# Will this change to a Trainium2 kernel pass its check?

The kernel runs 3 model parts in a row (dino, conformer, roberta) on the 8 cores of one Trainium2 chip. It is written with Tile and Bass and kept as a source tree under src/, which a build step joins into one file. The check builds it, runs it in the instruction-level simulator with the race detector on, and compares the outputs with a reference. The source before the change passes.

## The change

~~~diff
--- a/src/conformer/config.py
+++ b/src/conformer/config.py
@@ -10,7 +10,7 @@
 Q_SCALE = 0.088388348
 COLS = ((0, 512), (512, 384), (896, 128))
 HALO_TILES = ((0, 2), (2, 4), (4, 6), (6, 8))
-OUT_GROUPS = ((0, 512), (512, 512))
+OUT_GROUPS = ((0, 256), (256, 256), (512, 512))
 QUERY_STEPS = ((0,), (1,), (2,), (3, 4), (5, 6, 7))
 def input_shard_spec():
     die = ("core_b", "hbm")
--- a/src/conformer/layer.py
+++ b/src/conformer/layer.py
@@ -101,11 +101,11 @@
     rstd, invert = root_sqrt(nc, c.work, var, c.const.eps[EPS][:])
     for i, (lo, n) in enumerate(OUT_GROUPS):
         cols = slice(lo, lo + n)
-        t = c.ph.tile([P, n], F32, name=f"fin{i}", tag="fin", bufs=2)
-        centred_multiply(nc, t[:], x[:, cols], mean, gain[:, cols])
+        t = c.ph.tile([P, D // 2], F32, name=f"fin{i}", tag="fin", bufs=2)[:, 0:n]
+        centred_multiply(nc, t, x[:, cols], mean, gain[:, cols])
         if not i:
             invert()
-        scaled_add(nc, own[:, cols], t[:], rstd, bias[:, cols])
+        scaled_add(nc, own[:, cols], t, rstd, bias[:, cols])
         c.ex.to_pair(f"next{i}", (theirs[:, cols], own[:, cols]), sent="out_sent")
     for i, (lo, n) in enumerate(OUT_GROUPS):
         c.x_there = c.ex.arrives(f"next{i}", theirs[:, lo : lo + n])
--- a/src/roberta/start.py
+++ b/src/roberta/start.py
@@ -19,13 +19,17 @@
     for t in k.negm_tiles:
         nc.vector.memset(t[:], 0.0)
     k.warm_bank(8)
-def input_T(k, X, g):
-    ps = k.x_ps[X, g] = k.bank([P, 4, P], BF16)
-    for j in range(4):
-        k.transpose(ps[:, j, :], k.x_in[:, X, feat(1, 4 * g + j)], k.const.ident[:])
-def input_T_copy(k, X, g, on_act):
-    copy(k.nc, k.x_T[:, 4 * g : 4 * g + 4, half(X)], k.x_ps[X, g][:], on_act)
-    k.release(k.x_ps[X, g])
+def _input_tiles(n):
+    return range(2 * n, 2 * n + 2) if n < 4 else range(4 * (n - 4), 4 * (n - 4) + 4)
+def input_T(k, X, n):
+    kks = _input_tiles(n)
+    ps = k.x_ps[X, n] = k.bank([P, len(kks), P], BF16)
+    for j, kk in enumerate(kks):
+        k.transpose(ps[:, j, :], k.x_in[:, X, feat(1, kk)], k.const.ident[:])
+def input_T_copy(k, X, n, on_act):
+    kks = _input_tiles(n)
+    copy(k.nc, k.x_T[:, kks[0] : kks[-1] + 1, half(X)], k.x_ps[X, n][:], on_act)
+    k.release(k.x_ps[X, n])
 def bias_columns(k):
     _selector(k)
     k.params.turn(k.params.qkv)
--- a/src/roberta/steps.py
+++ b/src/roberta/steps.py
@@ -72,7 +72,8 @@
             "t": lambda: norm.transpose(n),
         }[kind]()
 FIRST = """
-    TA0 cA0@a kA0 kA1 TA1 cA1 columns kA2 kA3 KeA0@a KeA1 qA0 qA1 TB0 cB0 TB1 cB1@a qA2 qA3 QeA0@a QeA1
+    TA0 cA0@a TA1 cA1@a kA0 kA1 TA2 cA2@a TA3 cA3 columns kA2 kA3 KeA0@a KeA1 qA0 qA1 TB4 cB4 TB5 cB5@a qA2 qA3 QeA0@a
+    QeA1
     kB0 kB1 kB2 kB3 KeB0@a KeB1 qB0 qB1 qB2 qB3 QeB1@a QeB0@a SA1 MA1 SA0 VA0 VB0 VA1 VB1 VB2 mTA1 MA0 mTA0 mcA0 SB0 MB0
     STA0 PA0 mcA1@a VB3 VA2 VA3 VeA@a STA1 PA1 SB1 VeB PVA0 DA0 mTB0 mcB0 rsA PVA1 xTA0 xcA0@a STB0 PB0 RA1 DA1
     xTA1 xcA1 RA0 OA10 OA11 uA1@a OA0 OA1 uA0@a MB1 mTB1 mcB1 PVB0 STB1 PB1 DB0 xTB0 xcB0@a rsB aA1 z2 PVB1 DB1
~~~

## Review

The change splits OUT_GROUPS into three groups and splits the first roberta input transposes of half A into pairs. Where are OUT_GROUPS, input_T, x_ps, the "fin" tag and the "next" exchanges named in src/?

~~~text
$ grep -rnE 'OUT_GROUPS|input_T|x_ps|"fin"|next\{|out_sent|x_there|_input_tiles|FIRST\b' src
src/main.py:49:        roberta_stages.begin(roberta, conformer.x_next, conformer.x_there)
src/dino/config.py:26:V_FIRST = 2
src/dino/units.py:5:from src.dino.config import CHUNKS, E, H, NT, RING, TH, TL, UB, VW, V_FIRST, chunk_at
src/dino/units.py:45:        self.v_job = {(t, h): 0 for t in range(V_FIRST) for h in range(H)}
src/dino/attention.py:4:from src.dino.config import BIAS_V01, BIAS_V2, COL_V, E, G, H, HD, KT, NC, NT, RING, T, TG, TL, UB, VW, V_FIRST
src/dino/attention.py:98:        for t in range(V_FIRST, NT):
src/roberta/norm.py:53:    k.fin[X] = k.at("res").tile([P, D], BF16, name="fin", tag="res")
src/roberta/layer.py:7:from src.roberta.steps import ATTENTION, FIRST, LayerSteps
src/roberta/layer.py:47:            steps(FIRST)
src/roberta/start.py:22:def input_T(k, X, g):
src/roberta/start.py:23:    ps = k.x_ps[X, g] = k.bank([P, 4, P], BF16)
src/roberta/start.py:26:def input_T_copy(k, X, g, on_act):
src/roberta/start.py:27:    copy(k.nc, k.x_T[:, 4 * g : 4 * g + 4, half(X)], k.x_ps[X, g][:], on_act)
src/roberta/start.py:28:    k.release(k.x_ps[X, g])
src/roberta/plan.py:40:        self.u, self.res, self.fin, self.x_ps = {}, {}, {}, {}
src/roberta/steps.py:6:from src.roberta.start import bias_columns, input_T, input_T_copy, norm_columns, start_residual
src/roberta/steps.py:32:            "T": lambda: input_T(k, X, n),
src/roberta/steps.py:33:            "c": lambda: input_T_copy(k, X, n, on_act),
src/roberta/steps.py:74:FIRST = """
src/conformer/config.py:13:OUT_GROUPS = ((0, 512), (512, 512))
src/conformer/layer.py:7:from src.conformer.config import D, EPS, NT, OUT_GROUPS, TAPS
src/conformer/layer.py:102:    for i, (lo, n) in enumerate(OUT_GROUPS):
src/conformer/layer.py:104:        t = c.ph.tile([P, n], F32, name=f"fin{i}", tag="fin", bufs=2)
src/conformer/layer.py:109:        c.ex.to_pair(f"next{i}", (theirs[:, cols], own[:, cols]), sent="out_sent")
src/conformer/layer.py:110:    for i, (lo, n) in enumerate(OUT_GROUPS):
src/conformer/layer.py:111:        c.x_there = c.ex.arrives(f"next{i}", theirs[:, lo : lo + n])
src/conformer/layer.py:113:    c.y.send("out", "out_sent", (rows, own))
src/conformer/layer.py:115:    c.ex.leaves("out_sent", c.x_next[:], stop=True)
src/conformer/plan.py:7:from src.conformer.config import D, HALO_TILES, NT, OUT_GROUPS, QUERY_STEPS
src/conformer/plan.py:42:    *_mlp("f2"), *(f"halo{g}" for g in range(len(HALO_TILES))), *(f"next{i}" for i in range(len(OUT_GROUPS))),
src/conformer/plan.py:43:    "out", "out_sent",
~~~

The grep listed conformer/plan.py lines 42 and 43 as the place where names next0 onwards and out_sent are declared. How does the plan make those names?

~~~text
$ cat -n src/conformer/plan.py | sed -n '1,80p'
1	import concourse.bass as bass
2	from src.common.arena import bank_rows, rows
3	from src.common.exchange import Block
4	from src.common.names import CORES, F32, P
5	from src.common.program import Layer
6	from src.common.stream import Load, k_tiles
7	from src.conformer.config import D, HALO_TILES, NT, OUT_GROUPS, QUERY_STEPS
8	from src.dino.plan import LAST_SEMS
9	TILE = 2 * D
10	WEIGHT = NT * TILE
11	STAGES = ("conformer.begin", "conformer.mlp1", "conformer.attention", "conformer.conv", "conformer.mlp2")
12	REGIONS = rows(
13	    "conformer",
14	    ("recv", 2560, 8192, "dino.down", "attention"),
15	    ("const", 10752, 3328, "dino.down", "mlp2"),
16	    ("keep", 15968, 6 * TILE, "mlp1", "mlp2"),
17	    ("up", 28256, WEIGHT, "dino.down", "mlp2"),
18	    ("down", 44640, WEIGHT, "dino.down", "mlp2"),
19	    ("vectors", 61024, 4096, "dino.down", "mlp2"),
20	    ("part", 65120, 3 * TILE, "dino.down", "mlp2"),
21	    ("mlp1", 81248, 14336, "mlp1", "mlp1"),
22	    ("attention", 72032, 32256, "attention", "attention"),
23	    ("conv", 72032, 8320, "conv", "conv"),
24	    ("mlp2", 72032, 18432, "mlp2", "mlp2"),
25	    ("h", 106592, 4 * TILE, "dino.down", "mlp2"),
26	    ("k", 114784, WEIGHT, "dino.down", "conv"),
27	    ("q", 131168, WEIGHT, "dino.down", "conv"),
28	    ("v", 147552, WEIGHT, "dino.down", "conv"),
29	    ("work", 163936, 5152, "dino.down", "mlp2", 3),
30	    ("hid0", 169088, TILE, "begin", "mlp1"),
31	    ("handover.x", 169088, 2 * TILE, "conv", "roberta.first"),
32	    ("pick", 173728, 1792, "dino.down", "mlp2"),
33	    ("o", 175936, WEIGHT, "mlp1", "attention"),
34	    ("diag", 192320, 9 * TILE, "mlp1", "conv"),
35	)
36	def _mlp(name):
37	    return [*(f"{name}_{what}" for what in ("h1", "h2", "h3", "p", "p10", "p11", "sent"))]
38	EARLY_BLOCK = Block(
39	    *_mlp("f1"), *(f"q{i}" for i in range(len(QUERY_STEPS))), "k", "v", *(f"mix{s}" for s in range(1, CORES)), *LAST_SEMS
40	)
41	LATE_BLOCK = Block(
42	    *_mlp("f2"), *(f"halo{g}" for g in range(len(HALO_TILES))), *(f"next{i}" for i in range(len(OUT_GROUPS))),
43	    "out", "out_sent",
44	)
45	BANKS = bank_rows(
46	    "conformer", ("one", 0, 4, "begin", "mlp2", 4), ("up0", 4, 2, "begin", "begin"), ("two", 4, 4, "mlp1", "mlp2", 2)
47	)
48	class Conformer(Layer):
49	    def psum1(self, name, dtype=F32):
50	        return self.at("one").tile([P, 512 if dtype == F32 else 1024], dtype, name=name, tag="one")
51	    def psum2(self, name):
52	        return self.at("two").tile([P, 1024], F32, name=name, tag="two")
53	    def w(self, name, k, cols):
54	        return self.weight(name, k // 2)[:, k % 2, cols]
55	    def vec(self, name, i=0, n=1):
56	        return next(block for block in self.columns if name in block.names)(name, i, n)
57	def up_of(w, key):
58	    for k in range(NT):
59	        yield Load((key, k), ("conformer.up", k * TILE), [P, D], [(lambda t: t[:], w[k * P : (k + 1) * P, :])])
60	def loads(c):
61	    w = {name: ap[:, :] for name, ap in c.ins.items() if name.startswith("w_")}
62	    def heads(i):
63	        def piece(s):
64	            def src():
65	                head = (c.program.index("sync").rank + s) % CORES
66	                return w["w_o"][bass.ds(head * P, P), :]
67	            return lambda t: t[:, s % 4, :], src
68	        return Load(("o", i), ("conformer.o", i * WEIGHT // 2), [P, 4, D], [piece(s) for s in range(4 * i, 4 * i + 4)])
69	    def square(name, key, region):
70	        for i in range(NT // 2):
71	            place = (f"conformer.{region}", 2 * i * TILE)
72	            yield Load((key, i), place, [P, 2, D], k_tiles(w[name], 2, 2 * i, 2))
73	    yield from up_of(w["w_f1up"], "f1up")
74	    yield from square("w_f1down", "f1down", "down")
75	    yield from square("w_k", "k", "k")
76	    yield from square("w_q", "q", "q")
77	    yield heads(0)
78	    yield from square("w_v", "v", "v")
79	    yield heads(1)
80	    for i, region in enumerate(("conformer.q", "conformer.k")):
~~~

The grep showed that steps.py lines 32 and 33 map the kinds T and c to input_T and input_T_copy. Which steps follow the copies in FIRST?

~~~text
$ cat -n src/roberta/steps.py | sed -n '1,80p'
1	from src.common.names import ACTF
2	from src.common.steps import Steps
3	from src.roberta.attention import Attention
4	from src.roberta.ffn import Ffn
5	from src.roberta.norm import Norm
6	from src.roberta.start import bias_columns, input_T, input_T_copy, norm_columns, start_residual
7	TABLES = {"exp": ACTF.Exp, "gelu": ACTF.Gelu_apprx_tanh, "sqrt": ACTF.Sqrt}
8	class LayerSteps(Steps):
9	    def __init__(self, k, layer, prev):
10	        self.k, self.layer, self.prev = k, layer, prev
11	        self.att, self.ffn = Attention(k, layer), Ffn(k, layer)
12	        self.norms = {}
13	    def norm(self, site, X):
14	        if (site, X) not in self.norms:
15	            self.norms[site, X] = Norm(self.k, site, self.layer, X)
16	        return self.norms[site, X]
17	    def ffn_side(self):
18	        return self if self.ffn.started or self.prev is None else self.prev
19	    def step(self, kind, X, n, engine):
20	        k, att, ffn, on_act = self.k, self.att, self.ffn, engine == "a"
21	        if kind in TABLES:
22	            return k.nc.scalar.preload_act_table(TABLES[kind])
23	        if kind in ("columns", "normcolumns"):
24	            return (bias_columns if kind == "columns" else norm_columns)(k)
25	        if kind in ("a", "g", "n", "t", "e", "r", "fa", "fz", "fc", "fg", "fn", "ft", "fe", "fr"):
26	            site = int(kind[0] == "f")
27	            owner = self.ffn_side() if site else self
28	            return self.norm_step(owner.norm(site, X), kind[-1], n, on_act, engine)
29	        return {
30	            "w": lambda: k.burst(n, after=k.last_pe),
31	            "z": lambda: k.warm_bank(n),
32	            "T": lambda: input_T(k, X, n),
33	            "c": lambda: input_T_copy(k, X, n, on_act),
34	            "k": lambda: att.qk_piece("w_k", X, n),
35	            "q": lambda: att.qk_piece("w_q", X, n),
36	            "rs": lambda: start_residual(k, X),
37	            "V": lambda: att.v_mm(X, (2 * n, 2 * n + 1)),
38	            "Ve": lambda: att.v_evac(X, on_act),
39	            "K": lambda: att.qk_mm("w_k", X, (n,)),
40	            "Q": lambda: att.qk_mm("w_q", X, (n,)),
41	            "Ke": lambda: att.qk_evac("w_k", X, n, on_act),
42	            "Qe": lambda: att.qk_evac("w_q", X, n, on_act),
43	            "S": lambda: att.scores(X, n),
44	            "M": lambda: att.row_max(X, n),
45	            "mT": lambda: att.max_T(X, n),
46	            "mc": lambda: att.max_T_evac(X, n, on_act),
47	            "ST": lambda: att.probs_mm(X, n),
48	            "P": lambda: att.probs_exp(X, n),
49	            "PV": lambda: att.values(X, n),
50	            "D": lambda: att.divide(X, n),
51	            "xT": lambda: att.mix_T(X, n),
52	            "xc": lambda: att.mix_T_evac(X, n, on_act),
53	            "R": lambda: att.o_residual(X, n),
54	            "O": lambda: att.o_mm(X, n // 10, n % 10),
55	            "u": lambda: att.o_send(X, n, on_act),
56	            "up": lambda: ffn.up_first(X),
57	            "y": lambda: ffn.up_second(X, n),
58	            "ge": lambda: ffn.gelu_four(X, *divmod(n, 4)),
59	            "dn": lambda: ffn.down_mm(X, n // 10, range(4 * (n % 10), 4 * (n % 10) + 4)),
60	            "DN": lambda: ffn.down_both(X, range(4 * n, 4 * n + 4)),
61	            "fu": lambda: self.ffn_side().ffn.down_send(X, n),
62	        }[kind]()
63	    def norm_step(self, norm, kind, n, on_act, engine):
64	        return {
65	            "e": lambda: norm.evacuate(n, on_act),
66	            "r": lambda: norm.residual(self.k.nc.gpsimd if engine == "p" else self.k.nc.vector),
67	            "a": lambda: norm.add(n),
68	            "z": lambda: norm.sum(n),
69	            "c": lambda: norm.count(n),
70	            "g": lambda: norm.aggregate_last() if on_act else norm.aggregate(engine == "p"),
71	            "n": lambda: norm.normalize(n),
72	            "t": lambda: norm.transpose(n),
73	        }[kind]()
74	FIRST = """
75	    TA0 cA0@a kA0 kA1 TA1 cA1 columns kA2 kA3 KeA0@a KeA1 qA0 qA1 TB0 cB0 TB1 cB1@a qA2 qA3 QeA0@a QeA1
76	    kB0 kB1 kB2 kB3 KeB0@a KeB1 qB0 qB1 qB2 qB3 QeB1@a QeB0@a SA1 MA1 SA0 VA0 VB0 VA1 VB1 VB2 mTA1 MA0 mTA0 mcA0 SB0 MB0
77	    STA0 PA0 mcA1@a VB3 VA2 VA3 VeA@a STA1 PA1 SB1 VeB PVA0 DA0 mTB0 mcB0 rsA PVA1 xTA0 xcA0@a STB0 PB0 RA1 DA1
78	    xTA1 xcA1 RA0 OA10 OA11 uA1@a OA0 OA1 uA0@a MB1 mTB1 mcB1 PVB0 STB1 PB1 DB0 xTB0 xcB0@a rsB aA1 z2 PVB1 DB1
79	    RB1 z1 w14 normcolumns z1 xTB1 xcB1@a OB10 OB11 uB1@a RB0 OB0 OB1 uB0@a gelu aA0 gA nA0 tA0 nA1 tA1 eA4@a tA2 eA0 eA6
80	    eA1 eA7 eA2 eA3 upA eA5@a yA0 yA1 yA2 geA4 geA5 geA6 geA0 geA1 geA7 yA3 geA12 geA8 geA9 geA2 geA3 geA13
~~~

The diff and plan.py showed the tail loop, LATE_BLOCK sized by OUT_GROUPS and sends counted on out_sent. The hazards are the semaphore count of LATE_BLOCK, the out_sent count, arrival waits before x_in reads, fin slot reuse and bank order. How do to_pair, arrives and leaves in src/common/exchange.py count?

~~~text
$ cat -n src/common/exchange.py | sed -n '1,80p'
1	import contextlib
2	from collections import Counter, defaultdict
3	from dataclasses import dataclass
4	import concourse.bass as bass
5	from src.common.cores import ALL_ENGINES, arms, route, route_to_pair
6	from src.common.names import CORES, ENG, GROUPS
7	class Block:
8	    def __init__(self, *sems):
9	        self.sems = [*sems]
10	        assert len(set(sems)) == len(sems), "two semaphores of one name"
11	def ring_length(blocks):
12	    return max(len(a.sems) + len(b.sems) for a, b in zip(blocks, blocks[1:]))
13	PAIR = "pair"
14	@dataclass
15	class Send:
16	    to: object
17	    dst: object
18	    src: object
19	    sem: object
20	    sent: object = None
21	    mask: int | None = ALL_ENGINES
22	class Exchange:
23	    def __init__(self, tc, stack, blocks):
24	        self.tc, self.stack, self.cc, self.sems = tc, stack.enter_context(contextlib.ExitStack()), None, {}
25	        self.coming, self.going = defaultdict(Counter), defaultdict(Counter)
26	        self.blocks, self.ring = [*blocks], ring_length(blocks)
27	    def open(self, block, *shared):
28	        assert block is self.blocks.pop(0), "blocks open in the order of the plan"
29	        self.stack.close()
30	        late = {sem: self.sems[sem] for sem in (*self.coming, *self.going)}
31	        shared = [t if isinstance(t, bass.AP) else t[:] for t in shared]
32	        n = len(block.sems) if self.cc else self.ring
33	        opened = self.tc.collective(replica_groups=GROUPS, shared_outs=shared, sems=n, alternate_barrier_sems=True)
34	        self.cc = self.stack.enter_context(opened)
35	        self.sems = late | dict(zip(block.sems, self.cc.sems))
36	        assert len(self.sems) == len(late) + len(block.sems), "a name is still in use"
37	    def close(self):
38	        self.stack.close()
39	        assert not (self.coming or self.going), f"never awaited: {[*self.coming, *self.going]}"
40	    def post(self, *sends):
41	        for arm, rank in arms(self.tc, ENG.Pool):
42	            for send in sends:
43	                self._send(arm, rank, send)
44	    def _send(self, arm, rank, send):
45	        to, dst, src, sem = (each(rank) if callable(each) else each for each in (send.to, send.dst, send.src, send.sem))
46	        pid, rid, mask = route_to_pair(arm) if to is PAIR else route(arm, to, send.mask)
47	        done = {} if send.sent is None else {"local_sem": self.sems[send.sent]}
48	        self.cc.remote_dma(
49	            dst, src, remote_sem=self.sems[sem], pid=pid, routing_id=rid, dma_engine_mask=mask, **done
50	        )
51	        if arm.logical < CORES:
52	            self.coming[sem][rank ^ 1 if to is PAIR else to] += bin(mask).count("1")
53	            if send.sent is not None:
54	                self.going[send.sent][rank] += bin(mask).count("1")
55	    def expected(self, sem, rank=None):
56	        counts = self.coming.pop(sem)
57	        assert rank is not None or len({counts[r] for r in range(CORES)}) == 1, f"{sem}: {counts}"
58	        return counts[rank or 0]
59	    def arrives(self, sem, *dsts, n=None):
60	        return self.cc.wait_inc(self.sems[sem], n or self.expected(sem), acquire=list(dsts))
61	    def leaves(self, sent, *srcs, stop=False):
62	        counts = self.going.pop(sent)
63	        def wait(n):
64	            self.cc.wait_inc(self.sems[sent], n, acquire_for_writing=list(srcs), block_collective=stop)
65	        if len({counts[r] for r in range(CORES)}) == 1:
66	            return wait(counts[0])
67	        for _, rank in arms(self.tc, ENG.Pool):
68	            if counts[rank]:
69	                wait(counts[rank])
70	    def to_pair(self, sem, *copies, sent=None):
71	        by_side = lambda ap: (lambda rank: ap(rank % 2)) if callable(ap) else ap
72	        self.post(*(Send(PAIR, by_side(dst), by_side(src), sem, sent) for dst, src in copies))
73	    def swap(self, sem, *copies):
74	        self.to_pair(sem, *copies)
75	        self.arrives(sem, *(dst for dst, _ in copies))
76	    def all_to_all(self, sem, dst, src, pattern="R p (S t) -> S p R t"):
77	        inc = self.cc.remote_dma_broadcast_einops(dst, src, remote_sem=self.sems[sem], rearrange=pattern)
78	        return self.arrives(sem, dst, n=inc)
~~~

conformer/plan.py line 2 imports from src/common/arena.py, and the diff takes the fin tiles from c.ph and the transposes' banks from k.bank. How does arena.py place a bank of another size, and what happens when a slot is taken again?

~~~text
$ cat -n src/common/arena.py | sed -n '1,80p'
1	from dataclasses import dataclass, replace
2	from math import prod
3	from src.common.names import BANK, F32
4	@dataclass(frozen=True)
5	class Row:
6	    region: str
7	    first: int
8	    size: int
9	    since: str
10	    until: str
11	    bufs: int = 1
12	    psum: bool = False
13	def rows(layer, *table):
14	    full = lambda name: name if "." in name else f"{layer}.{name}"
15	    return tuple(Row(full(region), first, size, full(a), full(b), *bufs) for region, first, size, a, b, *bufs in table)
16	def bank_rows(layer, *table):
17	    table = [(region, first * BANK, size * BANK, *rest) for region, first, size, *rest in table]
18	    return tuple(replace(row, psum=True) for row in rows(layer, *table))
19	def bytes_of(shape, dtype):
20	    size = prod(shape[1:]) * (4 if "32" in str(dtype) else 2)
21	    return -(-size // 32) * 32
22	class Region:
23	    def __init__(self, arena, row):
24	        self.arena, self.row = arena, row
25	        self.used, self.slots, self.turns = 0, {}, {}
26	    def tile(self, shape, dtype, name, bufs=None, tag=None, at=None):
27	        self.arena.check_stage(self.row)
28	        size = bytes_of(shape, dtype)
29	        tag, bufs, room = tag or name, bufs or self.row.bufs, max(size, BANK) if self.row.psum else size
30	        if at is not None or tag not in self.slots:
31	            first = self.used if at is None else at
32	            self.slots[tag] = (self.row.first + first, room, bufs)
33	            self.used = max(self.used, first + room * bufs)
34	        offset, room, bufs = self.slots[tag]
35	        assert self.used <= self.row.size, f"{self.row.region}: {self.used} of {self.row.size} bytes used at {name}"
36	        assert size <= room, f"{self.row.region}: {name} is larger than its slot"
37	        if self.row.psum:
38	            turns = {} if bufs == 1 else {"tag": f"{self.row.region}.{tag}", "bufs": bufs}
39	            return self.arena.psum.tile(shape, dtype, name=name, offset=offset, **turns)
40	        n = self.turns[tag] = self.turns.get(tag, -1) + 1
41	        return self.arena.sbuf.tile(shape, dtype, name=name, offset=offset + n % bufs * room)
42	class Arena:
43	    def __init__(self, tc, stack, stages, plan):
44	        self.stages, self.now, self.regions = stages, 0, {}
45	        self.rows = {row.region: row for row in plan}
46	        assert len(self.rows) == len(plan), "two regions of one name"
47	        self.check_plan([row for row in plan if not row.psum], tc.nc.sbuf_bytes_remaining - 32)
48	        self.check_plan([row for row in plan if row.psum], 8 * BANK)
49	        self.sbuf = stack.enter_context(tc.sbuf_pool(name="arena", bufs=1))
50	        self.psum = stack.enter_context(tc.psum_pool(name="banks", bufs=1))
51	    def span(self, row):
52	        return self.stages.index(row.since), self.stages.index(row.until)
53	    def check_plan(self, table, room):
54	        table.sort(key=lambda row: row.first)
55	        for i, row in enumerate(table):
56	            a, b = self.span(row)
57	            assert row.first % 32 == 0 and row.first + row.size <= room, f"{row.region} does not fit"
58	            assert a <= b, row.region
59	            for other in table[i + 1 :]:
60	                a2, b2 = self.span(other)
61	                meet = other.first < row.first + row.size and a2 <= b and a <= b2
62	                assert not meet, f"{row.region} and {other.region} meet at byte {other.first}"
63	    def enter(self, stage):
64	        assert self.stages.index(stage) >= self.now, stage
65	        self.now = self.stages.index(stage)
66	    def check_stage(self, row):
67	        a, b = self.span(row)
68	        assert a <= self.now <= b, f"{row.region} is asked for a tile in {self.stages[self.now]}"
69	    def region(self, name):
70	        if name not in self.regions:
71	            self.regions[name] = Region(self, self.rows[name])
72	        return self.regions[name]
73	class Banks:
74	    def __init__(self, region):
75	        self.region = region
76	        self.free = list(range(8))
77	        self.held = {}
78	    def take(self, shape, dtype=F32, n=1):
79	        starts = [b for b in self.free if n == 1 or (b % 2 == 0 and b + 1 in self.free)]
80	        first = min(starts, key=lambda b: max(self.free.index(b + i) for i in range(n)))
~~~

steps.py line 3 imports Attention from src/roberta/attention.py, and lines 34 and 35 map the steps that follow the copies to qk_piece. In what order of kk and with what banks do qk_piece and qk_mm read x_T?

~~~text
$ cat -n src/roberta/attention.py | sed -n '1,80p'
1	import concourse.bass as bass
2	from src.common.elementwise import add, multiply
3	from src.common.matmul import Sums, accumulate, side_by_side
4	from src.common.names import ACTF, BF16, F32, P
5	from src.common.softmax import highest
6	from src.common.turn import copy, repeat, scale_shift
7	from src.roberta.config import COLS, DH, DL, H, KD, KO, T, VP, col, half
8	from src.roberta.traffic import send
9	class Attention:
10	    def __init__(self, k, layer):
11	        self.k, self.layer = k, layer
12	        self.qT = k.at("acts").tile([P, 4, T], BF16, name="qT")
13	        self.kT = k.at("acts").tile([P, 4, T], BF16, name="kT")
14	        self.v = k.v_tiles[layer % 2]
15	        self.ps, self.mT, self.pT, self.mix, self.mixT = {}, {}, {}, {}, {}
16	        self.sums = [Sums(k.nc, COLS) for _ in range(2)]
17	    def index(self, X, on_act):
18	        if self.layer:
19	            return X
20	        own = self.k.program.index("scalar" if on_act else "vector")
21	        return own.other if X else own.side
22	    def tokens(self, X, on_act):
23	        return half(X) if self.layer else bass.ds(self.index(X, on_act) * P, P)
24	    def v_mm(self, X, kks=range(KD)):
25	        k = self.k
26	        if kks[0] == 0:
27	            self.ps["v", X] = k.bank([P, DL])
28	        x, w = lambda kk: k.x_T[:, kk, half(X)], lambda kk: k.qkv(self.layer, "w_v", kk, slice(0, DL))
29	        k.last_pe = accumulate(k.nc, self.ps["v", X][:], x, w, kks, first=kks[0] == 0, last=kks[-1] == KD - 1)
30	    def v_evac(self, X, on_act):
31	        ps, X = self.ps["v", X], self.index(X, on_act)
32	        v = self.v[:, X : X + 1] if self.layer else self.v[:, bass.ds(X, 1)]
33	        dst = v[:, :, :, 0:DH].rearrange("p o h e -> p (o h) e")
34	        copy(self.k.nc, dst, ps[:].rearrange("p (h e) -> p h e", h=H), on_act)
35	        self.k.release(ps)
36	    def chunk(self, name, kk, c):
37	        return self.k.qkv(self.layer, name, kk, slice(P * c, P * (c + 1)))
38	    def qk_mm(self, name, X, chunks=range(4)):
39	        k = self.k
40	        for c in chunks:
41	            g, i = divmod(c, 2)
42	            if i == 0:
43	                self.ps[name, X, g] = k.bank([P, 2, P])
44	            ps = self.ps[name, X, g]
45	            w, x = lambda kk: self.chunk(name, kk, c), lambda kk: k.x_T[:, kk, half(X)]
46	            k.last_pe = accumulate(k.nc, ps[:, i, :], w, x, range(KD))
47	    def qk_piece(self, name, X, q):
48	        k = self.k
49	        if q == 0:
50	            for g in range(2):
51	                self.ps[name, X, g] = k.bank([P, 2, P])
52	        slots = [self.ps[name, X, g][:, i, :] for g in range(2) for i in range(2)]
53	        for kk in (2 * q, 2 * q + 1):
54	            w, x = lambda kk, c: self.chunk(name, kk, c), lambda kk: k.x_T[:, kk, half(X)]
55	            k.last_pe = side_by_side(k.nc, slots, 2, w, x, kk, range(KD))
56	    def qk_evac(self, name, X, g, on_act):
57	        k, ps = self.k, self.ps[name, X, g]
58	        dst, bias = (self.qT, "b_q") if name == "w_q" else (self.kT, "b_k")
59	        cs, qkv, tokens = slice(2 * g, 2 * g + 2), k.params.qkv, self.tokens(X, on_act)
60	        if on_act:
61	            for i in range(2):
62	                c = 2 * g + i
63	                scale_shift(k.nc, dst[:, c, tokens], ps[:, i, :], None, qkv(bias, self.layer, s=c), on_act)
64	        else:
65	            both = repeat(qkv.cols[:, cs, qkv.at[bias] + self.layer], P)
66	            add(k.nc, dst[:, cs, tokens], ps[:], both)
67	        k.release(ps)
68	    def scores(self, X, g):
69	        k = self.k
70	        s = self.ps["s", X, g] = k.bank([P, 2, 2, T], n=2)
71	        for pair in range(2):
72	            for par in range(2):
73	                rows = slice(64 * par, 64 * (par + 1))
74	                c = 2 * g + pair
75	                k.mm(s[:, par, pair, :], self.qT[rows, c, half(X)], self.kT[rows, c, :], True, True)
76	    def row_max(self, X, g):
77	        s, m = self.ps["s", X, g], self.k.negm_tiles[2 * X + g]
78	        highest(self.k.nc, m[:, 0:4], s[:].rearrange("p a b r -> p (a b) r"), negate=True)
79	        copy(self.k.nc, m[:, 64:68], m[:, 0:4])
80	        self.k.release(s)
~~~

arena.py lines 73 to 80 showed Banks choosing the earliest freed bank, but the rest of take and release lie below line 80. How do take and release work?

~~~text
$ cat -n src/common/arena.py | sed -n '78,100p'
78	    def take(self, shape, dtype=F32, n=1):
79	        starts = [b for b in self.free if n == 1 or (b % 2 == 0 and b + 1 in self.free)]
80	        first = min(starts, key=lambda b: max(self.free.index(b + i) for i in range(n)))
81	        for i in range(n):
82	            self.free.remove(first + i)
83	        t = self.region.tile(shape, dtype, name=f"b{first}", at=first * BANK)
84	        self.held[id(t)] = (t, range(first, first + n))
85	        return t
86	    def release(self, t):
87	        self.free.extend(self.held.pop(id(t))[1])
88	    def reorder(self):
89	        ((_, (held,)),) = self.held.values()
90	        self.free.sort(key=lambda b: (b // 2 != held // 2, b))
~~~

attention.py line 7 imports half from src/roberta/config.py, and the diff transposes the columns feat(1, kk). Which columns does feat(1, kk) select, and does a pair of kk stay within 256 columns?

~~~text
$ cat -n src/roberta/config.py | sed -n '1,40p'
1	from src.common.names import P
2	NL = 3
3	TEXTS = 4
4	T = 256
5	D = 1024
6	H = 8
7	DH = 64
8	DL = H * DH
9	F = 2048
10	KD, KO, KF = D // P, DL // P, F // P
11	VP = 66
12	EPS = 1e-5
13	COLS = [(0, 512), (512, 512), (512, 384), (896, 128), (0, 384), (384, 640)]
14	LAST_PART = 5
15	def col(ch):
16	    first, n = COLS[ch]
17	    return slice(first, first + n)
18	def half(X):
19	    return slice(P * X, P * (X + 1))
20	def feat(site, kk):
21	    if site == 0:
22	        return slice(P * kk, P * (kk + 1))
23	    s, j = divmod(kk, 2)
24	    return slice(256 * s + j, 256 * (s + 1), 2)
25	def input_shard_spec():
26	    return {
27	        **dict.fromkeys(("w_q", "w_k", "w_v", "w_up"), (None, None, "hbm")),
28	        **dict.fromkeys(("b_q", "b_k", "b_v", "b_up"), (None, "hbm")),
29	        **dict.fromkeys(("w_o", "w_down"), (None, "hbm", None)),
30	    }
~~~

Banks.take (arena.py 78 to 85) picks the earliest freed bank and needs an even pair for n=2, so bank order is a hazard; feat(1, kk) keeps pairs within 256 columns. attention.py lines 26 to 80 take banks in v_mm, qk_mm, qk_piece and, as pairs with n=2, in scores. Which banks do the later steps max_T, probs, values, mix_T and o take and release, so that the bank order can be worked through?

~~~text
$ cat -n src/roberta/attention.py | sed -n '80,159p'
80	        self.k.release(s)
81	    def max_T(self, X, g):
82	        k = self.k
83	        ps = self.ps["mT", X, g] = k.bank([P, P], BF16)
84	        k.transpose(ps[:], k.negm_tiles[2 * X + g][:], k.const.ident[:])
85	    def max_T_evac(self, X, g, on_act):
86	        k, ps = self.k, self.ps["mT", X, g]
87	        t = self.mT[X, g] = k.at("small").tile([P, P], BF16, name="mT", tag="mT")
88	        copy(k.nc, t[:], ps[:], on_act)
89	        k.release(ps)
90	    def probs_mm(self, X, g):
91	        k = self.k
92	        st = self.ps["st", X, g] = k.bank([P, 2, 2, 2, P], n=2)
93	        for pair in range(2):
94	            for par in range(2):
95	                rows = slice(64 * par, 64 * (par + 1))
96	                shift = self.mT[X, g][rows, :].unsqueeze(1).to_broadcast([64, 2, P])
97	                k.mm(st[:, par, pair, :, :], k.sel[rows, 2 * par + pair, :], shift, True, False)
98	            for kc in range(2):
99	                for par in range(2):
100	                    rows = slice(64 * par, 64 * (par + 1))
101	                    c = 2 * g + pair
102	                    k.mm(st[:, par, pair, kc, :], self.kT[rows, c, half(kc)], self.qT[rows, c, half(X)], False, kc == 1)
103	    def probs_exp(self, X, g):
104	        k, st = self.k, self.ps["st", X, g]
105	        p = self.pT[X, g] = k.at("prob").tile([P, 2, 2, 2, P], BF16, name="pT", tag="pT")
106	        flat = lambda t: t[:].rearrange("p a b c q -> p (a b c q)")
107	        k.nc.scalar.activation(flat(p), flat(st), ACTF.Exp, scale=0.125)
108	        k.release(st)
109	    def values(self, X, g):
110	        k = self.k
111	        ps = self.ps["pv", X, g] = k.bank([P, 4, VP])
112	        for i in range(4):
113	            pair, par = divmod(i, 2)
114	            p, v = lambda kc: self.pT[X, g][:, par, pair, kc, :], lambda kc: self.v[:, kc, 4 * g + i, 0 : DH + 1]
115	            k.last_pe = accumulate(k.nc, ps[:, i, 0 : DH + 1], p, v, range(2))
116	    def divide(self, X, g):
117	        k, nc = self.k, self.k.nc
118	        ps = self.ps["pv", X, g]
119	        mix = self.mix[X, g] = k.at("small").tile([P, 256], BF16, name="mix", tag="mix")
120	        rec = k.at("small").tile([P, 4], F32, name="rec", tag="rec")
121	        nc.vector.reciprocal(rec[:], ps[:, :, DH])
122	        multiply(nc, mix[:].rearrange("p (h e) -> p h e", h=4), ps[:, :, 0:DH], repeat(rec[:], DH))
123	        k.release(ps)
124	    def mix_T(self, X, g):
125	        k = self.k
126	        if X not in self.mixT:
127	            self.mixT[X] = k.at("small").tile([P, KO, P], BF16, name="mixT", tag="mixT")
128	        ps = self.ps["xT", X, g] = k.bank([P, 2, P], BF16)
129	        for j in range(2):
130	            k.transpose(ps[:, j, :], self.mix[X, g][:, P * j : P * (j + 1)], k.const.ident[:])
131	    def mix_T_evac(self, X, g, on_act):
132	        k, ps = self.k, self.ps["xT", X, g]
133	        for j in range(2):
134	            bias = k.params.qkv("b_v", self.layer, s=2 * g + j)
135	            scale_shift(k.nc, self.mixT[X][:, 2 * g + j, :], ps[:, j, :], None, bias, on_act)
136	        k.release(ps)
137	    def o_residual(self, X, ch):
138	        k, sums = self.k, self.sums[X]
139	        self.ps["o", X, ch] = k.bank([P, 512])
140	        sums.begin(ch, self.ps["o", X, ch])
141	        k.last_pe = sums.add_rows(ch, k.const.half, k.res[0, X])
142	    def o_mm(self, X, ch, g):
143	        mix, w_o = lambda kk: self.mixT[X][:, kk, :], lambda kk, cols: self.k.o(self.layer, kk, cols)
144	        self.k.last_pe = self.sums[X].add(ch, mix, w_o, range(2 * g, 2 * g + 2), last=g == 1)
145	    def o_send(self, X, ch, on_act=True):
146	        k, ps = self.k, self.ps["o", X, ch]
147	        copy(k.nc, k.u[0, X][:, col(ch)], ps[:], on_act)
148	        k.release(ps)
149	        send(k, 0, X, ch, k.u[0, X])
~~~

Bank order after FIRST depends on each further taker. Which lines in src/ take, release or request roberta banks?

~~~text
$ grep -rnE '\.bank\(|\.release\(|n=2|take\(|any_bank|warm_bank|banks' src
src/main.py:44:                dino_stages.shared(dino), release=lambda: dino_stages.release(dino),
src/main.py:52:                roberta, beside=lambda: conformer_stages.release(conformer),
src/dino/layer.py:8:from src.dino.plan import PIECES, SECOND_BLOCK, any_bank
src/dino/layer.py:31:            accs = [any_bank(k, b) for b in (i, i + 1)]
src/dino/guard.py:25:        self.k, self.banks = k, None
src/dino/guard.py:29:        if self.banks is None:
src/dino/guard.py:31:            scratch, self.bank = self.banks = tile(0), tile(1)
src/dino/plan.py:57:def any_bank(k, i):
src/dino/attention.py:70:        banks = [k.score_ps[1][:, g, :].bitcast(BF16) for g in range(G)]
src/dino/attention.py:71:        self.turned = [bank[:, 0 : KT * TG].rearrange("p (m t) -> p m t", t=TG) for bank in banks]
src/dino/ln1.py:47:        self.banks = [self.k.at("turned").tile([P, 8, P], BF16, name=f"turned{i}")[:, :, 0 : self.n] for i in range(2)]
src/dino/ln1.py:48:        for i, bank in enumerate(self.banks):
src/dino/ln1.py:51:        self.k.chunk_stored = copy(self.k.nc, self.k.h_own[self.c][:, 6 * i : 6 * i + 6], self.banks[i][:, 0:6], on_act)
src/dino/gate_up.py:30:def gate_up_tile(k, f, sets, pool, banks):
src/dino/gate_up.py:32:    if len(banks) == 1:
src/dino/gate_up.py:33:        accs, fresh = (banks[0][:, 0:n], banks[0][:, n : 2 * n]), (True, False)
src/dino/gate_up.py:35:        accs, fresh = [b[:, 0:n] for b in banks], (True, True)
src/dino/oproj.py:8:from src.dino.plan import any_bank
src/dino/oproj.py:70:    bank = lambda i: any_bank(k, i)
src/common/sync.py:45:    def __init__(self, program, banks, readers=None):
src/common/sync.py:46:        self.program, self.banks = program, banks
src/common/sync.py:59:                if n >= self.banks:
src/common/sync.py:60:                    pe.reach(*freed[n - self.banks])
src/common/arena.py:50:        self.psum = stack.enter_context(tc.psum_pool(name="banks", bufs=1))
src/common/arena.py:78:    def take(self, shape, dtype=F32, n=1):
src/roberta/params.py:39:            bank = self.k.bank([P, len(block.slices) * block.pitch], BF16)
src/roberta/params.py:41:            self.k.release(bank)
src/roberta/norm.py:39:        self.ps[kks[-1]] = bank = k.bank([P, len(kks), P], BF16)
src/roberta/norm.py:44:            self.k.release(self.ps.pop(kk))
src/roberta/layer.py:52:            k.banks.reorder()
src/roberta/start.py:21:    k.warm_bank(8)
src/roberta/start.py:23:    ps = k.x_ps[X, g] = k.bank([P, 4, P], BF16)
src/roberta/start.py:28:    k.release(k.x_ps[X, g])
src/roberta/plan.py:41:        self.banks = Banks(self.at("any"))
src/roberta/plan.py:42:        self.bank, self.release = self.banks.take, self.banks.release
src/roberta/plan.py:50:    def warm_bank(self, n):
src/roberta/plan.py:51:        ps = self.bank([P, 512])
src/roberta/plan.py:53:        self.release(ps)
src/roberta/steps.py:31:            "z": lambda: k.warm_bank(n),
src/roberta/attention.py:27:            self.ps["v", X] = k.bank([P, DL])
(69 lines in all)
~~~

The lines of attention.py and start.py give the takes up to o_send, and the grep listed params.py lines 39 and 41. How many banks does params.turn take for each block?

~~~text
$ cat -n src/roberta/params.py | sed -n '1,60p'
1	from src.common.columns import BroadcastRows, Columns
2	from src.common.names import ALU, BF16, P
3	from src.roberta.config import D, DL, KD, KF, NL, feat
4	from src.roberta.plan import RING
5	NORMS = ("g_a", "b_a", "g_m", "b_m")
6	class Params:
7	    def __init__(self, k):
8	        self.k, self.rows = k, {}
9	        per_layer = lambda names: [(name, NL) for name in names]
10	        self.qkv = Columns(k, per_layer(("b_q", "b_k", "b_v")), "qkv", [slice(P * c, P * (c + 1)) for c in range(4)], DL)
11	        ktiles = [feat(site, kk) for site in range(2) for kk in range(KD)]
12	        self.norms = Columns(k, per_layer(NORMS), "norms", ktiles, D)
13	        self.up = Columns(k, [("b_up", NL * KF)], "up")
14	        for block in (self.norms, self.qkv, self.up):
15	            block.make(k.at("vectors"))
16	    def _slab(self, i, shape, name, at=0):
17	        region, first = RING[i]
18	        return self.k.arena.region(region).tile(shape, BF16, name=name, at=first + at)
19	    def load(self, eng):
20	        ins, whole = self.k.ins, lambda name, ap: [ap[:, :]]
21	        self.qkv.load(self._slab(1, self.qkv.rows_shape(), "qkv_rows"), eng, source=whole)
22	        self.raw = BroadcastRows(self.k, self._slab(0, [P, 4, D], "raw"))
23	        self.raw.load(0, 3, ins["b_o"][0:1, :])
24	        self.norms.load(self._slab(1, self.norms.rows_shape(), "norm_rows", 1024), eng, source=whole)
25	        for p, name in ((0, "b_a"), (32, "b_m"), (64, "g_a"), (96, "g_m")):
26	            self.raw.load(p, 0, ins[name][:, :])
27	        in_chunks = lambda name, ap: [ap[:, :].rearrange("l (c m) -> (l c) m", m=P)]
28	        self.up.load(self._slab(1, self.up.rows_shape(), "up_rows", 3072), eng, source=in_chunks)
29	    def add_raw_rows(self):
30	        self.raw.load(0, 0, self.k.ins["b_down"][:, :], ALU.add)
31	        self.raw.load(32, 0, self.k.ins["b_o"][1:NL, :], ALU.add)
32	    def broadcast_rows(self, site, layer):
33	        for what, p in (("g", (64, 96)[site]), ("s", (0, 32)[site])):
34	            t = self.k.at("rows").tile([P, D], BF16, name=f"row_{what}{site}{layer}")
35	            self.raw.broadcast(t[:], p, layer)
36	            self.rows.setdefault((site, layer), []).append(t)
37	    def turn(self, *blocks):
38	        for block in blocks:
39	            bank = self.k.bank([P, len(block.slices) * block.pitch], BF16)
40	            block.turn_and_store(bank)
41	            self.k.release(bank)
42	    def gain(self, site, layer, kk):
43	        return self.norms(NORMS[2 * site], layer, s=KD * site + kk)
44	    def shift(self, site, layer, kk):
45	        return self.norms(NORMS[2 * site + 1], layer, s=KD * site + kk)
~~~

Working the takes of FIRST with turn taking one bank per block leaves pairs (0,1), (6,7), (0,1), (6,7), (0,1), (6,7), (4,5), (2,3) for SA1, SA0, SB0, STA0, STA1, SB1, STB0, STB1, so every n=2 request finds one. arena.py lines 37 to 41 place the third fin tile on the first one's offset, since n % bufs is 0 for it. Which instructions in src/common/elementwise.py do centred_multiply and scaled_add issue on a fin tile, and on which engine?

~~~text
$ cat -n src/common/elementwise.py | sed -n '1,50p'
1	from src.common.names import ALU
2	def _two(nc, out, a, b, op, engine):
3	    return (engine or nc.vector).tensor_tensor(out=out, in0=a, in1=b, op=op)
4	def add(nc, out, a, b, engine=None):
5	    return _two(nc, out, a, b, ALU.add, engine)
6	def subtract(nc, out, a, b, engine=None):
7	    return _two(nc, out, a, b, ALU.subtract, engine)
8	def multiply(nc, out, a, b, engine=None):
9	    return _two(nc, out, a, b, ALU.mult, engine)
10	def scaled_add(nc, out, a, scale, b):
11	    return nc.vector.scalar_tensor_tensor(out=out, in0=a, scalar=scale, in1=b, op0=ALU.mult, op1=ALU.add)
12	def shifted_multiply(nc, out, a, shift, b):
13	    return nc.vector.scalar_tensor_tensor(out=out, in0=a, scalar=shift, in1=b, op0=ALU.add, op1=ALU.mult)
14	def centred_multiply(nc, out, a, mean, b):
15	    return nc.vector.scalar_tensor_tensor(out=out, in0=a, scalar=mean, in1=b, op0=ALU.subtract, op1=ALU.mult)
16	def scale(nc, out, a, factor, engine=None):
17	    return (engine or nc.vector).tensor_scalar(out, a, factor, None, ALU.mult)
~~~

elementwise.py lines 10 to 15 put both fin instructions on nc.vector, so fin2 follows the accesses of fin0 in one queue. Does the check pass on the changed kernel?

## Verdict

1. The change sends the final rows in three groups instead of two, with a 2048-byte fin slot, and turns half A in four pairs of tiles; half B keeps two fours (TB4, TB5).
2. Arrivals: plan.py line 42 makes next2 from len(OUT_GROUPS). exchange.py lines 51 to 54 add mask bits per send, so next2 and out_sent are counted. Line 60 acquires each 256- or 512-column range. x_there becomes the last arrival.
3. Columns: feat(1, kk) keeps tiles 2s and 2s+1 in columns 256s to 256s+255. TA0 to TA3 cover eight tiles; kA0 and kA1 read tiles 0 to 3 after cA0 and cA1, kA2 and kA3 read 4 to 7 after cA2 and cA3.
4. fin2 reuses fin0's offset (arena.py lines 40 and 41). Both instructions on each tile are on nc.vector, in order.
5. Banks weigh most: one more rotation each at TA2 and TA3 changes which banks probs_mm gets. Worked through, the pairs are (0,1), (6,7), (0,1), (6,7), (0,1), (6,7), (4,5), (2,3); none fails. Each x_ps bank is released by its own copy.
6. Slots: LATE_BLOCK grows by one and ring_length follows. The semaphore limit and the descriptor ring capacity were not read and stay open, likely harmless. The kernel likely passes.

Forecast: passes.

## The check

~~~text
tile_stack_dino_conformer_roberta_b.py: 49 modules, 3550 lines
Relative error of output 0 in the simulator: 2.994e-03
Relative error of output 1 in the simulator: 4.722e-03
Relative error of output 2 in the simulator: 7.183e-03
1 passed
~~~

## What the pass rests on

The run passed with relative errors of 2.994e-03, 4.722e-03 and 7.183e-03. The candidate is the acquire range of next1, which guards columns 256 to 511 read by TB4. In what order does main.py run mlp_2, begin and layers?

~~~text
$ cat -n src/main.py | sed -n '24,62p'
24	    return {f"{layer}_{name}": axes for layer, spec in specs.items() for name, axes in spec.items()}
25	def tile_stack_dino_conformer_roberta_b_kernel(tc, ins, outs):
26	    with contextlib.ExitStack() as stack:
27	        program = Program(tc, ins, outs, stack, STAGES, PLAN, BLOCKS)
28	        dino = Layer(program, "dino", outs[0])
29	        conformer = conformer_plan.Conformer(program, "conformer", outs[1])
30	        roberta = roberta_plan.Roberta(program, "roberta", outs[2])
31	        dino.feed(dino_plan.loads(dino))
32	        conformer.feed(conformer_plan.loads(conformer))
33	        roberta.feed(roberta_plan.loads(roberta))
34	        got_all = dino_stages.attention(dino)
35	        dino_stages.mlp(dino, got_all)
36	        dino.enter("down")
37	        moments = conformer_stages.first_moments(conformer)
38	        down = dino_stages.down(dino, moments.count)
39	        program.const.more()
40	        conformer_stages.prefetch(conformer, after=dino.last_hidden)
41	        with tc.manual_schedule():
42	            conformer_stages.mlp_1(
43	                conformer, dino.rows[:, 0:1024], moments, lambda bank: LastChunk(down, bank),
44	                dino_stages.shared(dino), release=lambda: dino_stages.release(dino),
45	            )
46	            conformer_stages.attention(conformer)
47	            conformer_stages.convolution(conformer)
48	            conformer_stages.mlp_2(conformer, ahead=lambda after: roberta_stages.prefetch(roberta, after))
49	        roberta_stages.begin(roberta, conformer.x_next, conformer.x_there)
50	        with tc.manual_schedule():
51	            roberta_stages.layers(
52	                roberta, beside=lambda: conformer_stages.release(conformer),
53	                stores=lambda: (dino.y.store_halves(), conformer.y.store_halves()),
54	            )
55	        roberta_stages.finish(roberta)
56	        program.exchange.close()
~~~

A hold in src/common/stream.py on the last arrival could order weight loads, and through them the tensor engine, behind next2. Which lines in src/common/stream.py use the held instruction?

~~~text
$ grep -rnE 'def |hold|after|held|depend' src/common/stream.py
15:def k_tiles(src, per, first=0, n=None):
21:    def __init__(self, program):
23:        self.queue, self.loads, self.holds = deque(), {}, {}
24:        self.sent, self.held = [], None
26:    def feed(self, loads):
31:    def left(self, key):
33:    def amount(self, quarters):
40:    def use(self, key, piece=None):
46:    def tile(self, key):
48:    def _next(self):
51:            old = self.holds.get(load.place)
53:            self.holds[load.place] = load
60:    def hold(self, inst):
61:        self.held = inst
62:    def go(self, n, depth=None, after=None, reason="leave room for instructions and exchanges"):
68:            for first in (after, self.held):
69:                if first is not None and (room is None or i < room or first is self.held):
72:    def go_to(self, key, **how):
74:    def burst(self, n, depth, after=None):
87:        for earlier in (after, self.held):
90:    def burst_to(self, key, **how):
92:    def aside(self, copies, *tiles):
~~~

Does anything in src/roberta/traffic.py wait for the arrivals of next1 before half B is turned?

~~~text
$ cat -n src/roberta/traffic.py | sed -n '1,40p'
1	from src.common.names import BF16, ENG, P
2	from src.roberta.config import D, LAST_PART, TEXTS, col
3	from src.roberta.plan import BLOCK, ROWS
4	def open_block(k):
5	    k.recv = [k.at("recv").tile([P, D], BF16, name=f"recv{i}") for i in range(4)]
6	    k.ex.open(BLOCK, *k.recv, *k.y.landings)
7	def keys(site, half, ch):
8	    key = 1 if ch == 2 else ch
9	    return (site, half, key), (half, key)
10	def send(k, site, half, ch, u, last=False):
11	    dst, (arrival, done) = k.recv[2 * site + half], keys(site, half, ch)
12	    rows = lambda side: slice(64 * (1 - side), 64 * (2 - side)) if last else slice(0, P)
13	    part = lambda t: lambda side: t[rows(side), col(ch)]
14	    k.ex.to_pair(arrival, (part(dst), part(u)), sent=done)
15	    k.ex.leaves(done, u[:, col(ch)])
16	def receive(k, site, half, ch):
17	    dst = k.recv[2 * site + half]
18	    k.ex.arrives(keys(site, half, ch)[0], dst[:, col(ch)])
19	    return dst
20	def send_rows(k, X, ch=0):
21	    cols = slice(0, D) if X == 0 else col(ch)
22	    def rows(y, rank):
23	        text, h = divmod(rank, 2)
24	        first = 256 * text + P * X + 64 * h
25	        return y[first : first + 64, cols]
26	    def src(rank):
27	        return k.fin[X][64 * (rank % 2) : 64 * (rank % 2 + 1), cols]
28	    sem = lambda rank: ("rows", X, ch, rank // 2 if ch == LAST_PART else None)
29	    k.y.send(sem, "rows_sent", (rows, src), landing=ROWS.index((X, ch)))
30	    k.ex.leaves("rows_sent", k.fin[X][:, cols])
31	def finish(k):
32	    half_a = lambda y: y.rearrange("(t h p) d -> h p t d", t=TEXTS, h=2)[0]
33	    k.y.landed((("rows", 0, 0, None), 0, half_a))
34	    k.y.store(half_a)
35	    first_part = lambda y: y.rearrange("(t h p) d -> h p t d", t=TEXTS, h=2)[1][:, :, col(LAST_PART - 1)]
36	    of_text = lambda t: lambda y: y[256 * t + P : 256 * t + 2 * P, col(LAST_PART)]
37	    k.y.landed(
38	        (("rows", 1, LAST_PART - 1, None), 1, first_part), *((("rows", 1, LAST_PART, t), 2, of_text(t)) for t in range(TEXTS))
39	    )
40	    k.y.store(first_part, landing=1, queue=ENG.Activation)
~~~

main.py lines 41 to 54 hold both stages in manual_schedule around begin, and traffic.py lines 4 to 6 show no acquire of x_next. Does the changed kernel fail when columns 256 to 511 of theirs lose their own acquire?

The acquire range of next1 in conformer/layer.py line 111 makes the reads of columns 256 to 511 of theirs wait for the peer's second send. TB4 now depends on two arrivals: tiles 0 and 1 on next0, tiles 2 and 3 on next1. If next1 acquires columns 512 to 1023 instead, the count stays right and TB5 still waits for it, but TB4's last two transposes read columns 256 to 511, which next1 no longer acquires, so the race detector should report them against the peer's remote write.

~~~diff
--- a/src/conformer/layer.py
+++ b/src/conformer/layer.py
@@ -108,7 +108,7 @@
         scaled_add(nc, own[:, cols], t, rstd, bias[:, cols])
         c.ex.to_pair(f"next{i}", (theirs[:, cols], own[:, cols]), sent="out_sent")
     for i, (lo, n) in enumerate(OUT_GROUPS):
-        c.x_there = c.ex.arrives(f"next{i}", theirs[:, lo : lo + n])
+        c.x_there = c.ex.arrives(f"next{i}", theirs[:, 512:D] if i == 1 else theirs[:, lo : lo + n])
     rows = lambda y, rank: y[rank * P : (rank + 1) * P, :]
     c.y.send("out", "out_sent", (rows, own))
 def release(c):
~~~

Data race: the build likely succeeds, and the simulator's race detector likely stops with RaceCondition on x_next, between the peer's second send into columns 256 to 511 and a tensor transpose of TB4.

~~~text
tile_stack_dino_conformer_roberta_b.py: 49 modules, 3550 lines
E   concourse.bass_interp.WorkerRaceCondition: Worker process crashed during simulation: 1 (exit code 1), 3 (exit code 1), 4 (exit code 1), 7 (exit code 1)
E   Worker 1 raised bass_rust.RaceCondition: Multi-core race on x_next_13288: prior op issued by core 1, current op issued by core 0 (detected on core 0)
E   READ(x_next_13288) without proper synchronization with prior op WRITE(x_next_13288) that updates collective_5_88 to 64, but this READ only waited on collective_5_88 >= 48.
E   Prior Instruction I-16585 :  PL RemoteDMAHostgenTriggerAnt wait:S[monotonic_254]>=R[Pool_monotonic_254_cnt] out=[dt.bfloat16@x_next_13288_set+1280:[[2048, 128], [1, 256]]] in=[dt.bfloat16@x_next_13288_set+256:[[2048, 128], [1, 256]]] local_sem_update=SyncUpdate(sync_type='semaphore', id=113, ant_name='collective_8_88', update_mode='sem-add-imm', update_value=16, update_reg=None) dma_engine_masks=[65535] alu_ops=[0] n_srcs=[1] n_dsts=[1] dst_core_ids=[4] dst_routing_ids=[0] dst_write_sems=[110] dst_write_sem_names=['collective_5_88'] src_core_ids=[256] src_read_sems=[256] src_read_sem_names=['']  layer=timed_kernel
E   Current Instruction I-29108 :  PE Ldweights in=[dt.bfloat16@x_next_13288_set+1280:[[2048, 128], [2, 128]]] is_transpose=True tile_size=(128, 128) tile_position=(0, 0)  layer=timed_kernel
E   Prior WRITE AP: PhysicalAccessPattern(ap=[[2048, 128], [1, 256]], offset=1280, dtype=dt.bfloat16, dynamic_ap_info=None, memref='x_next_13288', memsetref='x_next_13288_set', shape_register=None, bass_ap=None)
E   Current READ AP: PhysicalAccessPattern(ap=[[2048, 128], [2, 128]], offset=1280, dtype=dt.bfloat16, dynamic_ap_info=None, memref='x_next_13288', memsetref='x_next_13288_set', shape_register=None, bass_ap=None)
E   Shadow view of prior WRITE:2962
E   Shadow view of current READ:2969
E   Prior Instruction Traceback:
E     File "test_sim_stack_dino_conformer_roberta_b.py", line 1161, in test_tile_stack_dino_conformer_roberta_b
E       _rtest()
E     File "test_sim_stack_dino_conformer_roberta_b.py", line 867, in test_tile_stack_dino_conformer_roberta_b
E       _ret = tile_stack_dino_conformer_roberta_b_kernel(tc, ins, outs)
E     File "src/main.py:48, in tile_stack_dino_conformer_roberta_b_kernel
E       conformer_layer__mlp_2(conformer, ahead=lambda after: roberta_layer__prefetch(roberta, after))
E     File "src/conformer/layer.py:91, in conformer_layer__mlp_2
E       conformer_layer__final_rows(c, c.x, moments, *conformer_layer__spread_output_vectors(c))
E     File "src/conformer/layer.py:109, in conformer_layer__final_rows
E       c.ex.to_pair(f"next{i}", (theirs[:, cols], own[:, cols]), sent="out_sent")
E     File "src/common/exchange.py:72, in to_pair
E       self.post(*(common_exchange__Send(common_exchange__PAIR, by_side(dst), by_side(src), sem, sent) for dst, src in copies))
E     File "src/common/exchange.py:43, in post
E       self._send(arm, rank, send)
E     File "src/common/exchange.py:48, in _send
E       self.cc.remote_dma(
E     File "concourse/tile.py", line 1128, in remote_dma
E   Current Instruction Traceback:
E     File "test_sim_stack_dino_conformer_roberta_b.py", line 1161, in test_tile_stack_dino_conformer_roberta_b
E       _rtest()
E     File "test_sim_stack_dino_conformer_roberta_b.py", line 867, in test_tile_stack_dino_conformer_roberta_b
E       _ret = tile_stack_dino_conformer_roberta_b_kernel(tc, ins, outs)
E     File "src/main.py:51, in tile_stack_dino_conformer_roberta_b_kernel
E       roberta_layer__layers(
E     File "src/roberta/layer.py:47, in roberta_layer__layers
E       steps(roberta_steps__FIRST)
E     File "src/common/steps.py:7, in __call__
E       self.step(kind, "AB".find(half) if half else 0, int(index or 0), engine)
E     File "src/roberta/steps.py:29, in step
...
E     File "src/roberta/plan.py:48, in transpose
E       self.last_pe = self.nc.tensor.transpose(out, in_, identity)
E   caused by RuntimeError: in instruction I-29108: OpDebugInfo(OpDebugInfoData { op_name: None, tensorizer_id: None, filename: Some("tile_stack_dino_conformer_roberta_b.py"), lineno: Some(2861), bass_funcname: Some("roberta_plan__Roberta.transpose"), kernel_name: Some("test_tile_stack_dino_conformer_roberta_b:timed_kernel"), 
E   (The other workers' errors are in this exception's `raised`, and on stderr.)
1 failed
~~~

## Why

With three OUT_GROUPS, src/conformer/layer.py makes three sends and three arrivals, and line 111 acquires for each arrival the columns of theirs, the second half of x_next, that the peer's send of that name wrote. TB4, which turns columns 0 to 511 of theirs, now reads data of both next0 and next1; so arranged, the kernel passed. With next1 acquiring columns 512 to 1023 instead, the simulator raised RaceCondition: a tensor-engine Ldweights read of x_next at offset 1280 had waited on collective_5_88 only for 48, while the peer's write there raises it to 64. The runs do not isolate the new step order in FIRST, the PSUM bank rotation or the shared fin slot. In these runs, half B's reads of received columns held where each arrival acquired the columns its send wrote, and raced where next1 acquired others.

Read before the verdict: src/conformer/plan.py:1-80, src/roberta/steps.py:1-80, src/common/exchange.py:1-80, src/common/arena.py:1-80, src/roberta/attention.py:1-80, src/common/arena.py:78-100, src/roberta/config.py:1-40, src/roberta/attention.py:80-159, src/roberta/params.py:1-60, src/common/elementwise.py:1-50.
